# Will this change to a Trainium2 kernel pass its check?

The kernel runs 4 model parts in a row (deberta, vae, musicgen, opt350) on the 8 cores of one Trainium2 chip. It is written with Tile and Bass and kept as a source tree under src/, which a build step joins into one file. The check builds it, runs it in the instruction-level simulator with the race detector on, and compares the outputs with a reference. The source before the change passes.

## The change

~~~diff
--- a/src/common/norms.py
+++ b/src/common/norms.py
@@ -45,9 +45,10 @@
         self.env, self.x, self.tiles, self.n, self.eps, self.c, self.w = env, x, tiles, n, eps, c, w
     def _spread(self, v):
         return v.unsqueeze(1).to_broadcast([128, self.tiles, self.n])
+    def cast(self):
+        self.env.nc.scalar.copy(out=self.w[:], in_=self.x[:])
     def center(self):
         env, nc, n = self.env, self.env.nc, self.n
-        nc.scalar.copy(out=self.w[:], in_=self.x[:])
         ps = env.banks("a")[:, :n]
         for k in range(self.tiles):
             nc.tensor.matmul(ps, lhsT=env.consts.ones[:], rhs=self.w[:, k, :], start=k == 0, stop=k == self.tiles - 1)
@@ -55,19 +56,27 @@
         nc.vector.tensor_scalar_mul(mean[:], ps, 1.0 / (128 * self.tiles))
         nc.vector.tensor_tensor(out=self.c[:], in0=self.x[:], in1=self._spread(mean[:]), op=ALU.subtract)
         nc.vector.tensor_mul(out=self.w[:], in0=self.c[:], in1=self.c[:])
-    def scale(self, gain, bias, out):
+    def _each(self, v):
+        return v.unsqueeze(2).to_broadcast([128, self.tiles, self.n])
+    def root(self, gain):
         env, nc, n = self.env, self.env.nc, self.n
-        each = lambda v: v.unsqueeze(2).to_broadcast([128, self.tiles, n])
         ps = env.banks("a")[:n, 0:1]
         for k in range(self.tiles):
             nc.tensor.matmul(ps, lhsT=self.w[:, k, :], rhs=env.consts.ones[:, 0:1], start=k == 0, stop=k == self.tiles - 1)
-        v, diag = env.small((1,), F32, "cn_v")[:n], env.small((n,), F32, "cn_diag")[:n]
+        v, self.diag = env.small((1,), F32, "cn_v")[:n], env.small((n,), F32, "cn_diag")[:n]
         nc.vector.tensor_scalar(out=v, in0=ps, scalar1=1.0 / (128 * self.tiles), scalar2=self.eps, op0=ALU.mult, op1=ALU.add)
         rsqrt(env, v, 1)
-        nc.vector.tensor_mul(out=self.c[:], in0=self.c[:], in1=each(gain))
-        nc.vector.tensor_scalar_mul(diag, env.consts.identf[:n, :n], v)
+        nc.vector.tensor_mul(out=self.c[:], in0=self.c[:], in1=self._each(gain))
+        nc.vector.tensor_scalar_mul(self.diag, env.consts.identf[:n, :n], v)
+    def scale(self, bias, out):
+        env, nc, n = self.env, self.env.nc, self.n
         ps = env.banks("a")[:, :n]
-        nc.tensor.matmul(ps, lhsT=env.consts.onesf[:n, :], rhs=diag, start=True, stop=True)
+        nc.tensor.matmul(ps, lhsT=env.consts.onesf[:n, :], rhs=self.diag, start=True, stop=True)
         nc.vector.tensor_mul(out=self.c[:], in0=self.c[:], in1=self._spread(ps))
-        nc.vector.tensor_add(out=out, in0=self.c[:], in1=each(bias))
+        nc.vector.tensor_add(out=out, in0=self.c[:], in1=self._each(bias))
+    def run(self, gain, bias, out):
+        self.cast()
+        self.center()
+        self.root(gain)
+        self.scale(bias, out)
 
--- a/src/deberta/attention.py
+++ b/src/deberta/attention.py
@@ -102,9 +102,10 @@
             then()
         return store
     def store_b(ps):
-        src = forwards(ps[E:128, 0:512])
-        nc.vector.tensor_scalar_mul(send[E:128, 0:4, :], src, col(EVEN, E, 128))
-        nc.scalar.activation(out=send[E:128, 4:8, :], in_=src, func=ACT.Copy, scale=col(ODD, E, 128))
+        t = env.arena("d_qtmp")[:].rearrange("p (s t) -> p s t", s=4)[E:128]
+        nc.scalar.copy(out=t, in_=forwards(ps[E:128, 0:512]))
+        for half, mask in ((0, EVEN), (1, ODD)):
+            nc.gpsimd.tensor_scalar_mul(send[E:128, 4 * half : 4 * half + 4, :], t, col(mask, E, 128))
     def store_rest(ps):
         rows = lambda lo, hi, first, n: send_rest[lo:hi, first : first + n, :].rearrange("p s t -> p (s t)").rearrange("p (a b) -> p a b", b=128)
         nc.scalar.copy(out=rows(0, E, 0, 8), in_=forwards(ps[0:E, 0:256]))
--- a/src/deberta/mlp.py
+++ b/src/deberta/mlp.py
@@ -7,7 +7,7 @@
     def __init__(self, env, w, cols, vectors):
         self.env, self.w, self.cols, self.vectors = env, w, cols, vectors
         self.buf = lambda name: env.arena("dm_" + name)
-    def _product(self, terms, bias):
+    def _product(self, terms, bias, fill=lambda n: None):
         nc, one = self.env.nc, self.env.consts.row
         self.z, self.stats = [], RowStats(self.env, 128, 2)
         for h, at in enumerate(HALVES):
@@ -17,6 +17,8 @@
             for i, (lhs, rhs, col) in enumerate(mine):
                 out = ps[:, :384] if col is None else ps[:, col - at.start : col - at.start + 128]
                 nc.tensor.matmul(out, lhsT=lhs, rhs=rhs if col is not None else rhs[:, at], start=False, stop=i == len(mine) - 1)
+                if i % 6 == 5:
+                    fill(1)
             self.z.append(ps[:, :384])
             self.stats.add(h, ps[:, :384])
     def _normalize(self):
@@ -39,10 +41,10 @@
                     nc.tensor.matmul(ps[:, i * 128 : (i + 1) * 128], lhsT=self.w["up"][:, k, 128 * f : 128 * (f + 1)], rhs=self.x1t[:, k, :], start=k == 0, stop=k == KD - 1)
             for i, f in enumerate(range(f0, f0 + PER)):
                 nc.scalar.activation(out=self.hid[:, f, :], in_=ps[:, i * 128 : (i + 1) * 128], func=ACT.Gelu_apprx_tanh, bias=self.cols["b_up"][:, f : f + 1], scale=1.0)
-    def down(self):
+    def down(self, fill):
         terms = [(self.x1t[:, k, :], self.env.consts.ident[:], 128 * k) for k in range(KD)]
         terms += [(self.hid[:, k, :], self.w["down"][:, k, :], None) for k in range(KF)]
-        self._product(terms, 1)
+        self._product(terms, 1, fill)
         self._normalize()
     def result(self, out, ready):
         env, nc = self.env, self.env.nc
--- a/src/deberta/rest.py
+++ b/src/deberta/rest.py
@@ -13,9 +13,13 @@
         self.env.nc.vector.tensor_add(out=z[:], in0=ps[:, : KD * N].rearrange("p (k t) -> p k t", k=KD), in1=b)
     def _norm(self, z, which, out):
         norm = ColumnNorm(self.env, z, KD, N, EPS, self.buf("c"), self.buf("w"))
+        norm.cast()
+        yield ANY
         norm.center()
         yield ANY
-        norm.scale(self.cols[f"g_{which}"], self.cols[f"b_{which}"], out[:])
+        norm.root(self.cols[f"g_{which}"])
+        yield ANY
+        norm.scale(self.cols[f"b_{which}"], out[:])
     def _product(self, ps, j, terms):
         for i, (lhs, rhs) in enumerate(terms):
             self.env.nc.tensor.matmul(ps[:, N * j : N * (j + 1)], lhsT=lhs, rhs=rhs, start=i == 0, stop=i == len(terms) - 1)
--- a/src/opt350/layer.py
+++ b/src/opt350/layer.py
@@ -31,8 +31,7 @@
         nc.vector.tensor_add(out=z[:], in0=ps, in1=x[:])
         nc.vector.tensor_add(out=z[:], in0=z[:], in1=spread(self.v[bias], KD))
         n = ColumnNorm(self.env, z, KD, B, EPS, self.buf("c"), self.buf("w"))
-        n.center()
-        n.scale(self.v[f"g_{norm}"], self.v[f"b_{norm}"], out[:])
+        n.run(self.v[f"g_{norm}"], self.v[f"b_{norm}"], out[:])
     def attention(self, y2):
         env, nc = self.env, self.env.nc
         self.xt, got = self.buf("xT"), self.buf("all")
--- a/src/schedule.py
+++ b/src/schedule.py
@@ -57,8 +57,9 @@
     d.main.up()
     rest = Filler(env.tc)
     rest.add(d.rest.attention_output(d.mix_rest, d.own_rest))
+    d.main.down(rest.step)
     rest.drain()
-    d.main.down()
+    v.w.turn()
     v.share_first(d.main.t, d.cols["g_m"], d.cols["b_m"])
     rest.add(d.rest.mlp())
     d.main.result(v.xh[:, :, HALO : HALO + OWN], KC)
--- a/src/vae/layer.py
+++ b/src/vae/layer.py
@@ -15,7 +15,6 @@
     def prepare(self):
         env = self.env
         self.groups = Groups(env)
-        self.w.turn()
         self.edges, self.got = env.arena("v_edges"), env.arena("v_got1")
         env.nc.gpsimd.memset(self.edges[0:4, :], 0.0)
         self.x = Exchange(env, [self.got[:8], self.edges[0:4, :]], sems=2)
~~~

## Review

The change moves v.w.turn() from the VAE prepare into src/schedule.py, and runs the main down product before rest.drain(), with rest.step as a filler. The first question is in which order src/schedule.py issues these steps before the change.

~~~text
$ cat -n src/schedule.py | sed -n '1,80p'
1	from concourse.bass import MemoryType
2	from src.common.arena import Arena, Banks
3	from src.common.consts import Consts, buffers
4	from src.common.stream import Stream
5	from src.common.weave import Filler
6	from src.deberta import layer as deberta
7	from src.deberta.config import MAIN0, T
8	from src.deberta.plan import BUFFERS as DEBERTA
9	from src.musicgen import layer as musicgen
10	from src.musicgen.plan import BUFFERS as MUSICGEN
11	from src.opt350 import layer as opt350
12	from src.opt350.plan import BUFFERS as OPT350
13	from src.stages import STAGES
14	from src.vae import layer as vae
15	from src.vae.config import HALO, KC, OWN
16	from src.vae.plan import BUFFERS as VAE
17	SMALL_SLOTS = 4
18	ARENA_BYTES = 188 * 1024
19	ROLES = {
20	    "t": (0, 1, 2),
21	    "o": (2, 1, 1),
22	    "sb": (3, 1, 1),
23	    "sa": (4, 2, 2),
24	    "a": (2, 1, 2),
25	    "g": (2, 1, 1),
26	    "r": (3, 1, 1),
27	    "m": (4, 1, 4),
28	    "w": (4, 1, 4),
29	}
30	def run_all(env):
31	    tc = env.tc
32	    with (
33	        tc.tile_pool(name="small", bufs=SMALL_SLOTS) as small,
34	        tc.tile_pool(name="arena", bufs=1) as arena,
35	        tc.tile_pool(name="banks", bufs=1, space=MemoryType.PSUM) as banks,
36	        tc.manual_schedule(),
37	    ):
38	        env.small_pool = small
39	        env.arena = Arena(env, arena, [*buffers(STAGES[0], STAGES[-1]), *DEBERTA, *VAE, *MUSICGEN, *OPT350], STAGES, ARENA_BYTES)
40	        env.banks = Banks(banks, ROLES)
41	        stages(env)
42	def stages(env):
43	    d, v, m, o = deberta.Layer(env), vae.Layer(env), musicgen.Layer(env), opt350.Layer(env)
44	    env.stream = Stream(env)
45	    d.load_first()
46	    env.consts = Consts(env)
47	    env.consts.warm(env, 8)
48	    hold = env.stream.hold
49	    d.project()
50	    d.attend()
51	    hold(d.mix_main[:])
52	    v.w.convs()
53	    v.w.projections()
54	    m.weights.outputs()
55	    d.main.attention_output(d.mix_main, d.own_main)
56	    v.prepare()
57	    d.main.up()
58	    rest = Filler(env.tc)
59	    rest.add(d.rest.attention_output(d.mix_rest, d.own_rest))
60	    rest.drain()
61	    d.main.down()
62	    v.share_first(d.main.t, d.cols["g_m"], d.cols["b_m"])
63	    rest.add(d.rest.mlp())
64	    d.main.result(v.xh[:, :, HALO : HALO + OWN], KC)
65	    rest.step(2)
66	    hold(v.got[:8])
67	    m.weights.source()
68	    v.first(rest.step)
69	    rest.step(2)
70	    hold(v.got[:8])
71	    m.weights.projections()
72	    v.second(rest.step)
73	    rest.add(v.w.turn_keys(), first=True)
74	    rest.step(5)
75	    hold(v.all[:])
76	    m.weights.mlp()
77	    o.weights.early()
78	    y0_main = d.collect(d.main)
79	    v.attention(rest.step)
80	    m.take(v.odd_rows)
~~~

The lines answer the order: v.prepare at 56, up at 57, rest.drain at 60, then down at 61; ROLES gives "a" (2, 1, 2) and "m" (4, 1, 4). The next question is how Arena and Banks place tiles.

~~~text
$ cat -n src/common/arena.py | sed -n '1,80p'
1	from concourse import mybir
2	from src.common.env import F32
3	ALIGN = 32
4	class Buf:
5	    def __init__(self, name, cols, dtype, first, last, bufs=1):
6	        self.name, self.cols, self.dtype, self.bufs = name, tuple(cols), dtype, bufs
7	        self.first, self.last = first, last
8	        n = mybir.dt.size(dtype)
9	        for c in self.cols:
10	            n *= c
11	        self.slot = -(-n // ALIGN) * ALIGN
12	        self.size = self.slot * bufs
13	def place(bufs, stages, limit):
14	    at = {s: i for i, s in enumerate(stages)}
15	    span = {b.name: (at[b.first], at[b.last]) for b in bufs}
16	    assert len(span) == len(bufs), "two buffers share a name"
17	    order = sorted(bufs, key=lambda b: (-(b.size * (1 + span[b.name][1] - span[b.name][0])), -b.size, b.name))
18	    placed, offsets = [], {}
19	    for b in order:
20	        lo, hi = span[b.name]
21	        busy = sorted((o, o + n) for o, n, l, h in placed if l <= hi and lo <= h)
22	        offset = 0
23	        for a, z in busy:
24	            if a - offset >= b.size:
25	                break
26	            offset = max(offset, z)
27	        assert offset + b.size <= limit, f"no room for {b.name}: {b.size} bytes from {offset}, limit {limit}"
28	        placed.append((offset, b.size, lo, hi))
29	        offsets[b.name] = offset
30	    return offsets
31	def peaks(bufs, stages):
32	    at = {s: i for i, s in enumerate(stages)}
33	    return {s: sum(b.size for b in bufs if at[b.first] <= i <= at[b.last]) for i, s in enumerate(stages)}
34	class Arena:
35	    def __init__(self, env, pool, bufs, stages, limit):
36	        self.pool, self.env = pool, env
37	        self.bufs = {b.name: b for b in bufs}
38	        self.offsets = place(bufs, stages, limit)
39	        self.top = max(self.offsets[b.name] + b.size for b in bufs)
40	    def __call__(self, name):
41	        b = self.bufs[name]
42	        return self.pool.tile([128, *b.cols], b.dtype, name=name, offset=self.offsets[name], bufs=b.bufs)
43	class Banks:
44	    BANK = 2048
45	    def __init__(self, pool, roles):
46	        self.pool, self.roles = pool, roles
47	    def __call__(self, role, dtype=F32, cols=None):
48	        first, width, slots = self.roles[role]
49	        cols = cols or width * self.BANK // mybir.dt.size(dtype)
50	        return self.pool.tile([128, cols], dtype, name=f"ps_{role}", tag=f"ps_{role}", offset=first * self.BANK, bufs=slots)
~~~

The arena places a buffer by its stage span and Banks maps a role to fixed banks. This look asks how Filler in src/common/weave.py takes its steps, and what step(n) does with generators and with the value ANY.

~~~text
$ cat -n src/common/weave.py | sed -n '1,80p'
1	PE, ANY = "pe", "any"
2	class Filler:
3	    def __init__(self, tc):
4	        self.tc, self.queue, self.kind = tc, [], None
5	    def add(self, pieces, first=False):
6	        self.queue.insert(0 if first else len(self.queue), [pieces, next(pieces)])
7	    def step(self, n=1, kind=ANY):
8	        self.tc.no_sync_barrier()
9	        while n > 0 and self.queue and (kind == ANY or self.queue[0][1] == PE):
10	            n -= 1
11	            self.queue[0][1] = next(self.queue[0][0], None)
12	            if self.queue[0][1] is None:
13	                self.queue.pop(0)
14	        self.tc.no_sync_barrier()
15	    def drain(self):
16	        self.step(1 << 30)
~~~

Filler.step runs pieces between two no_sync_barrier calls. The question now is which tiles and banks src/deberta/rest.py uses in its attention output and mlp pieces.

~~~text
$ cat -n src/deberta/rest.py | sed -n '1,80p'
1	from src.common.env import ACT, ALU, BF
2	from src.common.norms import ColumnNorm
3	from src.common.weave import ANY, PE
4	from src.deberta.config import D, EPS, KD, KF, OWN_REST
5	N = OWN_REST
6	def at(j):
7	    return slice(128 * j, 128 * (j + 1))
8	class Rest:
9	    def __init__(self, env, w, cols):
10	        self.env, self.w, self.cols, self.buf = env, w, cols, lambda n: env.arena(f"dr_{n}")
11	    def _evacuate(self, ps, z, bias):
12	        b = self.cols[bias].unsqueeze(2).to_broadcast([128, KD, N])
13	        self.env.nc.vector.tensor_add(out=z[:], in0=ps[:, : KD * N].rearrange("p (k t) -> p k t", k=KD), in1=b)
14	    def _norm(self, z, which, out):
15	        norm = ColumnNorm(self.env, z, KD, N, EPS, self.buf("c"), self.buf("w"))
16	        norm.center()
17	        yield ANY
18	        norm.scale(self.cols[f"g_{which}"], self.cols[f"b_{which}"], out[:])
19	    def _product(self, ps, j, terms):
20	        for i, (lhs, rhs) in enumerate(terms):
21	            self.env.nc.tensor.matmul(ps[:, N * j : N * (j + 1)], lhsT=lhs, rhs=rhs, start=i == 0, stop=i == len(terms) - 1)
22	    def attention_output(self, mix, x):
23	        w, ident, ps = self.w["wo"], self.env.consts.ident, self.env.banks("r")
24	        for j in range(KD):
25	            if j % 2 == 0:
26	                yield PE
27	            self._product(ps, j, [(x[:N, at(j)], ident[:N, :N]), *((w[:, r, at(j)], mix[:, r, :]) for r in range(8))])
28	        yield ANY
29	        z, self.x1 = self.buf("z"), self.buf("x1T")
30	        self._evacuate(ps, z, "b_o")
31	        yield from self._norm(z, "a", self.x1)
32	    def mlp(self):
33	        env, nc, x1, hid = self.env, self.env.nc, self.x1, self.buf("hid")
34	        for f0 in range(0, KF, 4):
35	            yield PE
36	            ps = env.banks("m")
37	            for i in range(4):
38	                for k in range(KD):
39	                    nc.tensor.matmul(ps[:, N * i : N * (i + 1)], lhsT=self.w["up"][:, k, at(f0 + i)], rhs=x1[:, k, :], start=k == 0, stop=k == KD - 1)
40	            for i in range(4):
41	                f = f0 + i
42	                nc.scalar.activation(out=hid[:, f, :], in_=ps[:, N * i : N * (i + 1)], func=ACT.Gelu_apprx_tanh, bias=self.cols["b_up"][:, f : f + 1], scale=1.0)
43	        ps = env.banks("r")
44	        for j in range(KD):
45	            yield PE
46	            self._product(ps, j, [(env.consts.ident[:], x1[:, j, :]), *((self.w["down"][:, k, at(j)], hid[:, k, :]) for k in range(KF))])
47	        yield ANY
48	        z, yt = self.buf("z"), self.buf("yT")
49	        self._evacuate(ps, z, "b_down")
50	        yield from self._norm(z, "m", yt)
51	        yield ANY
52	        ps = env.banks("t", BF, D)
53	        for k in range(KD):
54	            nc.tensor.transpose(ps[:N, at(k)], yt[:, k, :], env.consts.ident[:])
55	        self.y = self.buf("y")
56	        nc.vector.tensor_copy(out=self.y[:N, :], in_=ps[:N, :])
~~~

The rest uses bank role "r" with env.banks("r") at line 23 and dr_ buffers z, x1T, c, w; the norm's new yields split cast, centre, root and scale. The question now is which banks, tiles and engines _product and _normalize use in src/deberta/mlp.py.

~~~text
$ cat -n src/deberta/mlp.py | sed -n '1,70p'
1	from src.common.env import ACT, BF
2	from src.common.norms import RowStats, gained_transpose, normalize_halves
3	from src.deberta.config import D, EPS, KD, KF
4	HALVES = (slice(0, 384), slice(384, 768))
5	PER = 4
6	class Main:
7	    def __init__(self, env, w, cols, vectors):
8	        self.env, self.w, self.cols, self.vectors = env, w, cols, vectors
9	        self.buf = lambda name: env.arena("dm_" + name)
10	    def _product(self, terms, bias):
11	        nc, one = self.env.nc, self.env.consts.row
12	        self.z, self.stats = [], RowStats(self.env, 128, 2)
13	        for h, at in enumerate(HALVES):
14	            ps = self.env.banks("a")
15	            nc.tensor.matmul(ps[:, :384], lhsT=one[0:1, :], rhs=self.vectors[0:1, bias, at], start=True, stop=False)
16	            mine = [t for t in terms if t[2] is None or at.start <= t[2] < at.stop]
17	            for i, (lhs, rhs, col) in enumerate(mine):
18	                out = ps[:, :384] if col is None else ps[:, col - at.start : col - at.start + 128]
19	                nc.tensor.matmul(out, lhsT=lhs, rhs=rhs if col is not None else rhs[:, at], start=False, stop=i == len(mine) - 1)
20	            self.z.append(ps[:, :384])
21	            self.stats.add(h, ps[:, :384])
22	    def _normalize(self):
23	        mean, rs = self.stats.finish(EPS)
24	        self.t = self.buf("t")
25	        normalize_halves(self.env, self.z, mean, rs, [self.t[:, at] for at in HALVES])
26	    def attention_output(self, mix, x):
27	        terms = [(self.env.consts.ident[:], x[:], None), *((mix[:, r, :], self.w["wo"][:, r, :], None) for r in range(8))]
28	        self._product(terms, 0)
29	        self._normalize()
30	        self.x1t = self.buf("x1T")
31	        gained_transpose(self.env, self.t, 128, KD, self.cols["g_a"], self.cols["b_a"], self.x1t)
32	    def up(self):
33	        nc = self.env.nc
34	        self.hid = self.buf("hid")
35	        for f0 in range(0, KF, PER):
36	            ps = self.env.banks("m")
37	            for i, f in enumerate(range(f0, f0 + PER)):
38	                for k in range(KD):
39	                    nc.tensor.matmul(ps[:, i * 128 : (i + 1) * 128], lhsT=self.w["up"][:, k, 128 * f : 128 * (f + 1)], rhs=self.x1t[:, k, :], start=k == 0, stop=k == KD - 1)
40	            for i, f in enumerate(range(f0, f0 + PER)):
41	                nc.scalar.activation(out=self.hid[:, f, :], in_=ps[:, i * 128 : (i + 1) * 128], func=ACT.Gelu_apprx_tanh, bias=self.cols["b_up"][:, f : f + 1], scale=1.0)
42	    def down(self):
43	        terms = [(self.x1t[:, k, :], self.env.consts.ident[:], 128 * k) for k in range(KD)]
44	        terms += [(self.hid[:, k, :], self.w["down"][:, k, :], None) for k in range(KF)]
45	        self._product(terms, 1)
46	        self._normalize()
47	    def result(self, out, ready):
48	        env, nc = self.env, self.env.nc
49	        gained_transpose(env, self.t[:, 128 * ready :], 128, KD - ready, self.cols["g_m"][:, ready:], self.cols["b_m"][:, ready:], out[:, ready:])
50	        ps = env.banks("t", BF, D)
51	        for k in range(KD):
52	            nc.tensor.transpose(ps[:, 128 * k : 128 * (k + 1)], out[:, k, :], env.consts.ident[:])
53	        self.y = self.buf("y")
54	        nc.scalar.copy(out=self.y[:], in_=ps[:])
~~~

Line 14 takes banks("a") per half and line 20 keeps both halves for _normalize; the rest's norm pieces may also take "a" meanwhile, and "r" at bank 3 overlaps "a". The question is which banks and small tiles src/common/norms.py takes, and when.

~~~text
$ cat -n src/common/norms.py | sed -n '1,80p'
1	from src.common.env import ACT, ALU, BF, F32
2	def rsqrt(env, v, cols, out=None):
3	    half = env.consts.minus_half[: v.shape[0], :].to_broadcast([v.shape[0], cols])
4	    env.nc.gpsimd.tensor_tensor(out=v if out is None else out, in0=v, in1=half, op=ALU.pow)
5	    return v if out is None else out
6	class RowStats:
7	    def __init__(self, env, rows, parts):
8	        self.env, self.rows = env, rows
9	        self.st = env.small((parts, 6), F32, "ln_st")
10	    def add(self, i, x):
11	        self.env.nc.vector.bn_stats(out=self.st[: self.rows, i, :], in_=x)
12	    def finish(self, eps):
13	        env, n = self.env, self.rows
14	        mv = env.small((2,), F32, "ln_mv")
15	        env.nc.vector.bn_aggr(out=mv[:n, :], in_=self.st[:n, :, :])
16	        v = env.small((1,), F32, "ln_v")
17	        env.nc.vector.tensor_scalar_add(v[:n, :], mv[:n, 1:2], eps)
18	        return mv[:n, 0:1], rsqrt(env, v[:n, :], 1)
19	def normalize(env, x, mean, rs, out):
20	    env.nc.vector.tensor_scalar(out=out, in0=x, scalar1=mean, scalar2=rs, op0=ALU.subtract, op1=ALU.mult)
21	def normalize_halves(env, halves, mean, rs, outs):
22	    rows = mean.shape[0]
23	    shift = env.small((1,), F32, "ln_shift")[:rows]
24	    env.nc.vector.scalar_tensor_tensor(out=shift, in0=mean, scalar=-1.0, in1=rs, op0=ALU.mult, op1=ALU.mult)
25	    normalize(env, halves[0], mean, rs, outs[0])
26	    env.nc.scalar.activation(out=outs[1], in_=halves[1], func=ACT.Identity, bias=shift, scale=rs)
27	def gained_transpose(env, t, rows, tiles, gain, bias, out, times=1):
28	    nc = env.nc
29	    cut = (3 * tiles + 4) // 5 if times == 1 else tiles // 2
30	    parts = [(env.banks("t", BF, n * rows), lo, n) for lo, n in ((0, cut), (cut, tiles - cut))]
31	    for ps, lo, n in parts:
32	        for k in range(n):
33	            nc.tensor.transpose(ps[:, k * rows : (k + 1) * rows], t[:rows, 128 * (lo + k) : 128 * (lo + k + 1)], env.consts.ident[:rows, :rows])
34	    for part, (ps, lo, n) in enumerate(parts):
35	        for rep in range(times):
36	            for k in range(n):
37	                i = tiles * rep + lo + k
38	                src, g, b = ps[:, k * rows : (k + 1) * rows], gain[:, i : i + 1], bias[:, i : i + 1]
39	                if part:
40	                    nc.scalar.activation(out=out[:, i, :], in_=src, func=ACT.Identity, bias=b, scale=g)
41	                else:
42	                    nc.vector.tensor_scalar(out=out[:, i, :], in0=src, scalar1=g, scalar2=b, op0=ALU.mult, op1=ALU.add)
43	class ColumnNorm:
44	    def __init__(self, env, x, tiles, n, eps, c, w):
45	        self.env, self.x, self.tiles, self.n, self.eps, self.c, self.w = env, x, tiles, n, eps, c, w
46	    def _spread(self, v):
47	        return v.unsqueeze(1).to_broadcast([128, self.tiles, self.n])
48	    def center(self):
49	        env, nc, n = self.env, self.env.nc, self.n
50	        nc.scalar.copy(out=self.w[:], in_=self.x[:])
51	        ps = env.banks("a")[:, :n]
52	        for k in range(self.tiles):
53	            nc.tensor.matmul(ps, lhsT=env.consts.ones[:], rhs=self.w[:, k, :], start=k == 0, stop=k == self.tiles - 1)
54	        mean = env.small((n,), F32, "cn_mean")
55	        nc.vector.tensor_scalar_mul(mean[:], ps, 1.0 / (128 * self.tiles))
56	        nc.vector.tensor_tensor(out=self.c[:], in0=self.x[:], in1=self._spread(mean[:]), op=ALU.subtract)
57	        nc.vector.tensor_mul(out=self.w[:], in0=self.c[:], in1=self.c[:])
58	    def scale(self, gain, bias, out):
59	        env, nc, n = self.env, self.env.nc, self.n
60	        each = lambda v: v.unsqueeze(2).to_broadcast([128, self.tiles, n])
61	        ps = env.banks("a")[:n, 0:1]
62	        for k in range(self.tiles):
63	            nc.tensor.matmul(ps, lhsT=self.w[:, k, :], rhs=env.consts.ones[:, 0:1], start=k == 0, stop=k == self.tiles - 1)
64	        v, diag = env.small((1,), F32, "cn_v")[:n], env.small((n,), F32, "cn_diag")[:n]
65	        nc.vector.tensor_scalar(out=v, in0=ps, scalar1=1.0 / (128 * self.tiles), scalar2=self.eps, op0=ALU.mult, op1=ALU.add)
66	        rsqrt(env, v, 1)
67	        nc.vector.tensor_mul(out=self.c[:], in0=self.c[:], in1=each(gain))
68	        nc.vector.tensor_scalar_mul(diag, env.consts.identf[:n, :n], v)
69	        ps = env.banks("a")[:, :n]
70	        nc.tensor.matmul(ps, lhsT=env.consts.onesf[:n, :], rhs=diag, start=True, stop=True)
71	        nc.vector.tensor_mul(out=self.c[:], in0=self.c[:], in1=self._spread(ps))
72	        nc.vector.tensor_add(out=out, in0=self.c[:], in1=each(bias))
~~~

ColumnNorm takes banks("a") at lines 51, 61 and 69, as Main._product does per half; whether the down product holds both slots when the norm pieces come depends on KF. The question is what KF, KD and OWN_REST are.

~~~text
$ cat -n src/deberta/config.py | sed -n '1,40p'
1	T, D, E, FF = 1280, 768, 64, 3072
2	KD, KF, RT = D // 128, FF // 128, T // 128
3	EPS = 1e-05
4	SCALE = 0.125
5	MAIN0, MAIN, REST = 256, 1024, 256
6	OWN_MAIN, OWN_REST = 128, 32
7	BIAS_W = 2559
~~~

KF is 24 and KD 6, so each half has 3 + 24 = 27 terms and 4 fill steps. This look asks what the docs say of tiles placed at an explicit offset, of slot rotation, and of releases and deadlock.

~~~text
$ grep -rnE 'manual_schedule|offset=|deadlock|release|rotat' docs
(library or docs, not printed)
~~~

The docs grep pointed to docs/trainium-docs/programming-models/02-tile.md, lines 29, 48, 184 and 246. The question is what the page says a first write waits for.

~~~text
$ cat -n docs/trainium-docs/programming-models/02-tile.md | sed -n '24,68p'
(library or docs, not printed)
~~~

Page 02-tile.md showed that a tile's first write waits for the last use of earlier tiles on its bytes. The question is when store_b runs, in src/deberta/attention.py.

~~~text
$ cat -n src/deberta/attention.py | sed -n '64,135p'
64	            ahead, following, now, behind = get(i + 2), get(i + 1), get(i), get(i - 1)
65	            if now:
66	                self.weights(now)
67	            if following:
68	                self.minimum(following)
69	            if ahead:
70	                self.scores(ahead, 0)
71	            if now or ending:
72	                bank = env.banks("t", BF)
73	            if now:
74	                early = self.turn(now, 0, SPLIT, bank)
75	            if ending:
76	                done = self.finish(bank, *ending[:2])
77	            if now:
78	                nc.vector.tensor_copy(out=now.pt[:, : 128 * SPLIT], in_=early)
79	            if ahead:
80	                self.scores(ahead, 1)
81	            if i in meanwhile:
82	                meanwhile[i]()
83	            if behind:
84	                nc.scalar.copy(out=behind.pt[:, 128 * SPLIT :], in_=behind.late)
85	                self.product(behind)
86	            if ending:
87	                ending[2](done)
88	                ending = None
89	            if now:
90	                now.late = self.turn(now, SPLIT, RT)
91	            if behind and behind.end:
92	                units, store = behind.end
93	                ending = (self.divide(len(units)), units, store)
94	def forwards(x):
95	    return x.rearrange("p (a b) -> p a b", b=128)[:, :, ::-1]
96	def batches(env, q, tables, send, send_rest, sent):
97	    ta, tb, tr = (tables[n] for n in "abr")
98	    nc, col = env.nc, env.consts.col
99	    def store_a(first, then=lambda: None):
100	        def store(ps):
101	            nc.scalar.copy(out=send[0:E, first : first + 4, :], in_=forwards(ps[0:E, 0:512]))
102	            then()
103	        return store
104	    def store_b(ps):
105	        src = forwards(ps[E:128, 0:512])
106	        nc.vector.tensor_scalar_mul(send[E:128, 0:4, :], src, col(EVEN, E, 128))
107	        nc.scalar.activation(out=send[E:128, 4:8, :], in_=src, func=ACT.Copy, scale=col(ODD, E, 128))
108	    def store_rest(ps):
109	        rows = lambda lo, hi, first, n: send_rest[lo:hi, first : first + n, :].rearrange("p s t -> p (s t)").rearrange("p (a b) -> p a b", b=128)
110	        nc.scalar.copy(out=rows(0, E, 0, 8), in_=forwards(ps[0:E, 0:256]))
111	        for half, mask in ((0, EVEN), (1, ODD)):
112	            nc.vector.tensor_scalar_mul(rows(E, 128, 4 * half, 4), forwards(ps[E:128, 256:384]), col(mask, E, 128))
113	    a = [Unit(0, q.a[:, MAIN0 + 128 * k : MAIN0 + 128 * (k + 1)], ta[:, 896 - 128 * k : 896 - 128 * k + T]) for k in range(8)]
114	    b = [Unit(1, q.b[:, 128 * k : 128 * (k + 1)], tb[:, 384 - 128 * k : 384 - 128 * k + T]) for k in range(4)]
115	    rest = [Unit(0, q.a[:, 128 * k : 128 * (k + 1)], ta[:, 1152 - 128 * k : 1152 - 128 * k + T]) for k in range(2)]
116	    return [(a[0:4], store_a(0)), (b, store_b), (a[4:8], store_a(4, sent)), ([*rest, Unit(1, q.b[:, 512:640], tr[:, 0:T])], store_rest)]
~~~

This look asks where d_qtmp is declared and used.

~~~text
$ grep -rnE 'd_qtmp|_qtmp|def turn|\.turn\(|dr_|v_turn' src
src/opt350/layer.py:16:        self.v.turn()
src/deberta/layer.py:40:        self.heads.turn()
src/deberta/project.py:28:        self.a, self.b, self.t = env.arena("d_qa"), env.arena("d_qb"), env.arena("d_qtmp")
src/deberta/plan.py:13:    Buf("d_qtmp", (512,), F32, "d_in", "d_att"),
src/deberta/plan.py:41:    *(Buf(f"dr_{n}", (KD, OWN_REST), t, "d_mlp", "v3") for n, t in (("z", F32), ("c", F32), ("w", BF), ("x1T", BF), ("yT", BF))),
src/deberta/plan.py:42:    Buf("dr_hid", (KF, OWN_REST), BF, "v1", "v3"),
src/deberta/plan.py:43:    Buf("dr_y", (D,), BF, "v2", "m1"),
src/deberta/rest.py:10:        self.env, self.w, self.cols, self.buf = env, w, cols, lambda n: env.arena(f"dr_{n}")
src/deberta/attention.py:32:    def turn(self, u, lo, hi, ps=None):
src/deberta/attention.py:74:                early = self.turn(now, 0, SPLIT, bank)
src/deberta/attention.py:90:                now.late = self.turn(now, SPLIT, RT)
src/musicgen/layer.py:24:        self.weights.cols.turn()
src/vae/layer.py:18:        self.w.turn()
src/vae/attention.py:24:def turn_rows(env, x, rows, which, engine=None):
src/vae/weights.py:21:    def turn_keys(self):
src/vae/weights.py:30:    def turn(self):
src/vae/weights.py:31:        self.cols.turn()
src/common/stream.py:40:    def turn(self):
~~~

The grep showed d_qtmp declared for stages d_in to d_att at src/deberta/plan.py line 13 and also taken in src/deberta/project.py line 28. The order of that use against store_b is not yet shown. The question is where src/deberta/layer.py calls the queries and the batches.

~~~text
$ cat -n src/deberta/layer.py | sed -n '1,80p'
1	from src.common.env import ACT
2	from src.common.exchange import Collect, Exchange
3	from src.deberta.attention import Attention, batches
4	from src.deberta.config import KD, MAIN0, OWN_MAIN, OWN_REST, T
5	from src.deberta.inputs import Inputs
6	from src.deberta.mlp import Main
7	from src.deberta.project import Keys, Queries, Values, transpose_tile
8	from src.deberta.rest import Rest
9	class Layer:
10	    def __init__(self, env):
11	        self.env = env
12	        self.inputs = Inputs(env)
13	    def load_first(self):
14	        inp, self.x, self.w = self.inputs, {}, {}
15	        inp.identify("act", "vector")
16	        self.bv, self.heads = inp.value_bias(), inp.head_vectors()
17	        for name, i, n in (("", 2, 1), ("v", 3, 1), ("", 4, 2), ("k", 6, 2), ("q", 8, 2), ("", 0, 2)):
18	            self.x |= inp.x_tiles(i, n)
19	            if name:
20	                self.w[name] = inp.head_columns(name)
21	        inp.identify("sync")
22	        self.tables = {n: inp.table(n) for n in "abr"}
23	    def load_rest(self):
24	        inp = self.inputs
25	        self.own_main, self.own_rest = inp.own_rows()
26	        self.mlp_w = {"wo": inp.output_weight()}
27	        self.cols, self.vectors = inp.vectors()
28	        self.mlp_w["up"], self.mlp_w["down"] = inp.mlp_weights()
29	    def project(self):
30	        env, inp = self.env, self.inputs
31	        xt = env.arena("d_xT")
32	        for i in (2, 3):
33	            transpose_tile(env, xt, i, self.x[i])
34	        inp.arrange(self.w["v"])
35	        v = Values(env, self.w["v"], self.bv, xt)
36	        v.add(2)
37	        for i in (4, 5):
38	            transpose_tile(env, xt, i, self.x[i])
39	            v.add(i - 1)
40	        self.heads.turn()
41	        inp.arrange(self.w["k"])
42	        k = Keys(env, self.w["k"], self.heads["k"], xt)
43	        self.q = Queries(env, self.w["q"], self.heads["q"], xt)
44	        k.add(256, 512)
45	        v.add(5)
46	        for i in (6, 7, 8, 9):
47	            transpose_tile(env, xt, i, self.x[i])
48	            if i == 6:
49	                inp.arrange(self.w["q"])
50	                self.q.first()
51	            else:
52	                v.add(i - 1)
53	        k.add(768, 512)
54	        for i in (0, 1):
55	            transpose_tile(env, xt, i, self.x[i])
56	            v.add(9 if i == 0 else 0)
57	        k.add(0, 256)
58	        inp.negate(self.tables["a"])
59	        self.q.second()
60	        v.add(1)
61	        self.kt, self.v = k.t, v.v
62	        for n in "br":
63	            inp.negate(self.tables[n])
64	    def attend(self):
65	        env = self.env
66	        att = Attention(env, self.kt, self.v)
67	        send, send_rest = env.arena("d_send"), env.arena("d_send_rest")
68	        self.mix_main, self.mix_rest = env.arena("d_mix"), env.arena("d_mix_rest")
69	        x = Exchange(env, [self.mix_main[:], self.mix_rest[:]], sems=2)
70	        self.load_rest()
71	        def sent():
72	            x.scatter(self.mix_main[:], send[:].rearrange("p s t -> p (s t)"), 0)
73	        att.run(batches(env, self.q, self.tables, send, send_rest, sent), {6: self.q.rest, 9: self.cols.turn})
74	        x.scatter(self.mix_rest[:], send_rest[:].rearrange("p s t -> p (s t)"), 1)
75	        x.close()
76	        self.main = Main(env, self.mlp_w, self.cols, self.vectors)
77	        self.rest = Rest(env, self.mlp_w, self.cols)
78	        env.nc.scalar.preload_act_table(ACT.Gelu_apprx_tanh)
79	    def collect(self, rows):
80	        n, lo, hi = (OWN_MAIN, MAIN0, T) if rows is self.main else (OWN_REST, 0, MAIN0)
~~~

src/deberta/layer.py line 73 runs q.rest at index 6; store_b runs at index 9, when unit 7's batch ends, so d_qtmp's earlier use precedes it. Does the check stop at the third tile of role "a"?

## Verdict

1. The change runs the rest's attention_output as filler inside Main.down. Before, rest.drain() at src/schedule.py line 60 finished those pieces before down took a bank.
2. Each half has 3 + 24 = 27 terms, so fill(1) runs at i = 5, 11, 17, 23. The four steps of half 0 run the three product pairs, then evacuation and cast. The first step of half 1, at i = 5, runs norm.center.
3. Role "a" is (2, 1, 2): two slots, banks 2 and 3. At that step both halves hold one. center takes a third (src/common/norms.py line 51), and its matmul precedes terms 6 to 26 of half 1 on PE.
4. A tile's first write waits for the last use of earlier tiles there. Half 0 is last read at norms.py line 25, with statistics that need half 1's bn_stats, hence PE's later matmuls. Half 1 is also unfinished. Under the manual order either slot closes a cycle.
5. If half 0 takes bank 3, it also collides with the open "r" tile (bank 3), whose products come later on PE: again a cycle.
6. d_qtmp spans d_in to d_att; q.rest (index 6) precedes store_b (index 9): closed.
7. Heaviest risk: step 4. The build likely refuses with a deadlock.

Forecast: deadlock.

## The check

~~~text
tile_stack_deberta_vae_musicgen_opt350.py: 37 modules, 1796 lines
E   concourse.bass_interp.DeadlockException: Deadlock detected!
E   Tile ps_a_1547 (needed by I-1548, InstMatmult from src/common/norms.py:54) is waiting for a slot of tag 'ps_a' (without tag= or offset=, a tile's tag is its name) of pool 'banks' (bufs=2); all of that tag's slots are held by ps_a_1440, ps_a_1538.
E   If the tiles on a line above must be live at the same time, raise bufs= for their tag or give some of them another tag.
E   If tiles on the same bytes must be live at the same time, give one of them other bytes, for example with offset= or a larger ring window.
Core 0 deadlocked waiting for tile slot ps_a_1547 (space=PSUM, bytes=262144, tag=Some("ps_a_banks_101")) in I-1548
(cores stuck: [0]; every core's waits and its program are in check.log)
1 failed
~~~

## Finding the cause

The output answers yes: ps_a_1547 at src/common/norms.py line 54 finds both slots held by ps_a_1440 and ps_a_1538. The question now is where later steps of the rest run, from line 62 of src/schedule.py on.

~~~text
$ cat -n src/schedule.py | sed -n '54,115p'
54	    m.weights.outputs()
55	    d.main.attention_output(d.mix_main, d.own_main)
56	    v.prepare()
57	    d.main.up()
58	    rest = Filler(env.tc)
59	    rest.add(d.rest.attention_output(d.mix_rest, d.own_rest))
60	    d.main.down(rest.step)
61	    rest.drain()
62	    v.w.turn()
63	    v.share_first(d.main.t, d.cols["g_m"], d.cols["b_m"])
64	    rest.add(d.rest.mlp())
65	    d.main.result(v.xh[:, :, HALO : HALO + OWN], KC)
66	    rest.step(2)
67	    hold(v.got[:8])
68	    m.weights.source()
69	    v.first(rest.step)
70	    rest.step(2)
71	    hold(v.got[:8])
72	    m.weights.projections()
73	    v.second(rest.step)
74	    rest.add(v.w.turn_keys(), first=True)
75	    rest.step(5)
76	    hold(v.all[:])
77	    m.weights.mlp()
78	    o.weights.early()
79	    y0_main = d.collect(d.main)
80	    v.attention(rest.step)
81	    m.take(v.odd_rows)
82	    rest.drain()
83	    v.all_rows()
84	    y0_main.store()
85	    m.source()
86	    hold(m.got[:])
87	    o.weights.output()
88	    m.self_attention(9)
89	    y0_rest = d.collect(d.rest)
90	    hold(m.all[:])
91	    o.weights.mlp()
92	    m.cross_attention(9)
93	    y0_rest.store()
94	    y1_all = v.collect()
95	    m.mlp_first()
96	    o.keys()
97	    y1_all.store()
98	    y2 = m.mlp_second()
99	    o.attention(y2)
100	    m.store()
101	    o.mlp()
~~~

The question here is which banks are open in src/vae/attention.py.

~~~text
$ cat -n src/vae/attention.py | sed -n '1,80p'
1	from src.common.env import ACT, ALU, AX, BF, F32
2	from src.common.products import columns_product
3	from src.vae.config import C, KC, OWN, SCALE
4	def transposed_product(env, w, h, evacuate):
5	    for o in range(KC):
6	        evacuate(o, columns_product(env, w, h, KC, OWN, slice(128 * o, 128 * (o + 1))))
7	def add_column(env, out, ps, column, o):
8	    if o % 2:
9	        env.nc.scalar.activation(out=out, in_=ps, func=ACT.Identity, bias=column, scale=1.0)
10	    else:
11	        env.nc.vector.tensor_scalar(out=out, in0=ps, scalar1=column, scalar2=None, op0=ALU.add)
12	def queries(env, w, h, a):
13	    nc, qt, q2, b_q = env.nc, env.arena("v_qT"), env.arena("v_q2T"), w.cols["b_q"]
14	    neg = env.small((KC,), F32, "v_nega")
15	    nc.vector.tensor_scalar_mul(neg[:], a[:], -SCALE)
16	    transposed_product(env, w.w["q"], h, lambda o, ps: add_column(env, qt[:, o, :], ps, b_q[:, o : o + 1], o))
17	    def scaled(o, ps):
18	        if o % 2:
19	            nc.scalar.activation(out=q2[:, o, :], in_=ps, func=ACT.Copy, scale=neg[:, o : o + 1])
20	        else:
21	            nc.vector.tensor_scalar_mul(q2[:, o, :], ps, neg[:, o : o + 1])
22	    transposed_product(env, w.w["kT"], qt, scaled)
23	    return q2
24	def turn_rows(env, x, rows, which, engine=None):
25	    for r in which:
26	        ps = env.banks("t", BF, C)
27	        for k in range(KC):
28	            env.nc.tensor.transpose(ps[:, 128 * k : 128 * (k + 1)], x[:, k // 2, r, k % 2, :], env.consts.ident[:])
29	        if (engine or "av"[r % 2]) == "a":
30	            env.nc.scalar.copy(out=rows[:, r, :], in_=ps[:])
31	        else:
32	            env.nc.vector.tensor_copy(out=rows[:, r, :], in_=ps[:])
33	def weights(env, q2, x):
34	    nc = env.nc
35	    low = env.small((2,), F32, "v_low")
36	    halves = []
37	    for h in range(2):
38	        ps = env.banks("m")
39	        for k in range(KC):
40	            nc.tensor.matmul(ps[:], lhsT=q2[:, k, :], rhs=x[:, k // 2, 4 * h : 4 * h + 4, k % 2, :], start=k == 0, stop=k == KC - 1)
41	        nc.vector.tensor_reduce(out=low[:, h : h + 1], in_=ps[:], axis=AX.X, op=ALU.min)
42	        halves.append(ps)
43	    lowest = env.small((1,), F32, "v_lowest")
44	    nc.vector.tensor_tensor(out=lowest[:], in0=low[:, 0:1], in1=low[:, 1:2], op=ALU.min)
45	    p, total = env.arena("v_p"), env.small((2,), F32, "v_total")
46	    for h, ps in enumerate(halves):
47	        nc.scalar.activation(out=p[:, 512 * h : 512 * (h + 1)], in_=ps[:], func=ACT.Exp, bias=lowest[:], scale=-1.0, accum_out=total[:, h : h + 1])
48	    return p, total
49	def attend(env, w, p, total, rows, a, b):
50	    nc, ident, pt, o = env.nc, env.consts.ident, env.arena("v_pT"), env.banks("g")
51	    for h in range(2):
52	        ps = env.banks("t", BF, 512)
53	        for r in range(4):
54	            nc.tensor.transpose(ps[:, 128 * r : 128 * (r + 1)], p[:, 512 * h + 128 * r : 512 * h + 128 * (r + 1)], ident[:])
55	        nc.vector.tensor_copy(out=pt[:, 4 * h : 4 * h + 4, :], in_=ps[:].rearrange("p (r t) -> p r t", r=4))
56	    for r in range(8):
57	        nc.tensor.matmul(o[:], lhsT=pt[:, r, :], rhs=rows[:, r, :], start=r == 0, stop=r == 7)
58	    inv = env.small((1,), F32, "v_inv")
59	    nc.vector.tensor_tensor(out=inv[:], in0=total[:, 0:1], in1=total[:, 1:2], op=ALU.add)
60	    nc.vector.reciprocal(inv[:], inv[:])
61	    m, mt, vt, b_v = env.arena("v_mix"), env.arena("v_mixT"), env.arena("v_vT"), w.cols["b_v"]
62	    nc.vector.tensor_scalar_mul(m[:, 0:256], o[:, 0:256], inv[:])
63	    nc.scalar.activation(out=m[:, 256:512], in_=o[:, 256:512], func=ACT.Copy, scale=inv[:])
64	    for h in range(2):
65	        ps = env.banks("t", BF, 256)
66	        for i in range(2):
67	            k = 2 * h + i
68	            nc.tensor.transpose(ps[:, 128 * i : 128 * (i + 1)], m[:, 128 * k : 128 * (k + 1)], ident[:])
69	        for i in range(2):
70	            k = 2 * h + i
71	            src, ak, bk = ps[:, 128 * i : 128 * (i + 1)], a[:, k : k + 1], b[:, k : k + 1]
72	            if h:
73	                nc.scalar.activation(out=mt[:, k, :], in_=src, func=ACT.Identity, bias=bk, scale=ak)
74	            else:
75	                nc.vector.tensor_scalar(out=mt[:, k, :], in0=src, scalar1=ak, scalar2=bk, op0=ALU.mult, op1=ALU.add)
76	    transposed_product(env, w.w["v"], mt, lambda o, ps: add_column(env, vt[:, o, :], ps, b_v[:, o : o + 1], o))
77	    return vt
~~~

The question here is at which points src/vae/layer.py calls fill in second and attention, and with how many steps.

~~~text
$ cat -n src/vae/layer.py | sed -n '58,125p'
58	        self.x.close()
59	    def second(self, fill):
60	        env, nc, c, half = self.env, self.env.nc, self.w.cols, self.w.half
61	        a, b = self.groups.scale_shift(self.got, half["g_r2"], half["b_r2"])
62	        fill(1, PE)
63	        self.got, self.all = env.arena("v_got3"), env.arena("v_all")
64	        self.x = Exchange(env, [self.got[:8], self.all[:]], sems=3)
65	        self.x2, xb = env.arena("v_x2"), env.arena("v_x2b")
66	        silu = Silu(env, self.y, a, b, env.arena("v_h2"), OWN + 2)
67	        env.consts.warm(env, 4)
68	        silu.start(1, self.ends)
69	        nc.scalar.preload_act_table(ACT.Exp)
70	        def evacuate(o, ps):
71	            nc.vector.scalar_tensor_tensor(out=self.x2[:, o, :], in0=ps, scalar=c["b_c2c"][:, o : o + 1], in1=self.own[:, o, :], op0=ALU.add, op1=ALU.add)
72	            nc.scalar.copy(out=xb[:, o, :], in_=self.x2[:, o, :])
73	        convolve(env, self.w.taps[1], silu, OWN, evacuate)
74	        halves = [(self.all[:, i].rearrange("p r k t -> p r (k t)"), xb[:, 2 * i : 2 * i + 2, :].rearrange("p k t -> p (k t)")) for i in range(2)]
75	        self.x.gather(*halves[0], 1)
76	        self._share(self.x2, 3)
77	        self.x.gather(*halves[1], 2)
78	        self.x.close()
79	    def attention(self, fill):
80	        env, nc, c = self.env, self.env.nc, self.w.cols
81	        rows = env.arena("v_rows")
82	        turn_rows(env, self.all, rows, range(5), "a")
83	        a, b = self.groups.scale_shift(self.got, c["g_at"], c["b_at"])
84	        h = env.arena("v_h3")
85	        for k in range(KC):
86	            if k % 2:
87	                nc.scalar.activation(out=h[:, k, :], in_=self.x2[:, k, :], func=ACT.Identity, bias=b[:, k : k + 1], scale=a[:, k : k + 1])
88	            else:
89	                nc.vector.tensor_scalar(out=h[:, k, :], in0=self.x2[:, k, :], scalar1=a[:, k : k + 1], scalar2=b[:, k : k + 1], op0=ALU.mult, op1=ALU.add)
90	        q = queries(env, self.w, h, a)
91	        turn_rows(env, self.all, rows, range(5, 8), "v")
92	        p, total = weights(env, q, self.all)
93	        fill(2, PE)
94	        mt = attend(env, self.w, p, total, rows, a, b)
95	        self.y3 = env.arena("v_y3")
96	        transposed_product(env, self.w.w["o"], mt, lambda o, ps: nc.vector.scalar_tensor_tensor(out=self.y3[:, o, :], in0=ps, scalar=c["b_o"][:, o : o + 1], in1=self.x2[:, o, :], op0=ALU.add, op1=ALU.add))
97	    def odd_rows(self, out):
98	        env = self.env
99	        ps = env.banks("t", BF, C)
100	        for k in range(KC):
101	            env.nc.tensor.transpose(ps[0:64, 128 * k : 128 * (k + 1)], self.y3[:, k, 1::2], env.consts.ident[:])
102	        env.nc.vector.tensor_copy(out=out, in_=ps[0:64, :])
103	    def all_rows(self):
104	        env, self.out = self.env, self.env.arena("v_y")
105	        ps = env.banks("t", BF, C)
106	        for k in range(KC):
107	            env.nc.tensor.transpose(ps[:, 128 * k : 128 * (k + 1)], self.y3[:, k, :], env.consts.ident[:])
108	        env.nc.scalar.copy(out=self.out[:], in_=ps[:])
109	    def collect(self):
110	        return Collect(self.env, "y1_rows", self.out[:], self.env.outs[1], OWN)
~~~

The question here is which files in src/ name ColumnNorm, so that a role given to it reaches every user.

~~~text
$ grep -rnE 'ColumnNorm|\.center\(|\.scale\(|banks\("(w|m)"|KC.*=|_norm\(' src
src/opt350/layer.py:3:from src.common.norms import ColumnNorm
src/opt350/layer.py:29:    def _norm(self, z, ps, x, bias, norm, out):
src/opt350/layer.py:33:        n = ColumnNorm(self.env, z, KD, B, EPS, self.buf("c"), self.buf("w"))
src/opt350/layer.py:49:        self._norm(self.buf("z"), self._tiles("o", got, KD, KD), self.xt, "b_o", "a", self.x1)
src/opt350/layer.py:61:        self._norm(self.buf("z2"), total, self.x1, "b_down", "m", yt)
src/opt350/attention.py:33:    ps = env.banks("m")
src/opt350/attention.py:56:    o = env.banks("m")
src/deberta/mlp.py:38:            ps = self.env.banks("m")
src/deberta/project.py:11:    ps = env.banks("m")
src/deberta/project.py:62:        ps = self.env.banks("m")
src/deberta/rest.py:2:from src.common.norms import ColumnNorm
src/deberta/rest.py:14:    def _norm(self, z, which, out):
src/deberta/rest.py:15:        norm = ColumnNorm(self.env, z, KD, N, EPS, self.buf("c"), self.buf("w"))
src/deberta/rest.py:18:        norm.center()
src/deberta/rest.py:22:        norm.scale(self.cols[f"b_{which}"], out[:])
src/deberta/rest.py:35:        yield from self._norm(z, "a", self.x1)
src/deberta/rest.py:40:            ps = env.banks("m")
src/deberta/rest.py:54:        yield from self._norm(z, "m", yt)
src/musicgen/layer.py:90:            ps = env.banks("m")
src/vae/config.py:2:KC = C // 128
src/vae/layer.py:44:            nc.vector.tensor_add(out=self.xh[:, 0:KC, at : at + 2], in0=m[:, :, src : src + 2], in1=spread(self.bias, 2))
src/vae/groups.py:26:        nc.tensor.matmul(ps[:8, : 2 * KC], lhsT=self.sum[:], rhs=mv[:], start=True, stop=True)
src/vae/groups.py:37:        rsqrt(env, t, KC, out=sq)
src/vae/groups.py:39:        nc.tensor.matmul(ps[:, : 2 * KC], lhsT=self.spread[:8, :], rhs=total.rearrange("p k m -> p (k m)"), start=True, stop=True)
src/vae/conv.py:3:    banks = [env.banks("m") for _ in range(KC)]
src/vae/conv.py:8:                env.nc.tensor.matmul(banks[o][:, :width], lhsT=taps[j][:, k, 128 * o : 128 * (o + 1)], rhs=silu.h[:, k, j : j + width], start=k == 0 and j == 0, stop=k == KC - 1 and j == 2)
src/vae/attention.py:38:        ps = env.banks("m")
src/common/products.py:10:    ps = ps if ps is not None else env.banks("m")[:, :n]
src/common/products.py:15:    ps = ps if ps is not None else env.banks("m")[:n, : cols.stop - cols.start]
src/common/products.py:20:    ps = env.banks("m")[:, :cols]
src/common/consts.py:45:        ps = env.banks("w")
src/common/heads.py:12:        lo, ps = slice(E * h, E * (h + 1)), env.banks("m")
src/common/heads.py:28:    o = env.banks("m")
src/common/norms.py:43:class ColumnNorm:
src/common/norms.py:79:        self.center()
src/common/norms.py:81:        self.scale(bias, out)
~~~

The lines at src/deberta/rest.py show that each norm starts after its product was evacuated. Giving ColumnNorm role "m" in its three bank lines also moves the norms of src/opt350/layer.py. The question is whether any "m" tile stays open across the calls of _norm there.

~~~text
$ cat -n src/opt350/layer.py | sed -n '14,70p'
14	    def keys(self):
15	        self.v = self.weights.v
16	        self.v.turn()
17	        self.kt = transpose_keys(self.env, self.weights.kp)
18	        self.tables = constants(self.env)
19	    def _new_token(self, name, w, bias, scale=1.0):
20	        t = self.buf(name)
21	        ps = columns_product(self.env, self.w[w], self.xt, KD, B)
22	        self.env.nc.vector.tensor_scalar(out=t[:], in0=ps, scalar1=self.v[bias], scalar2=scale, op0=ALU.add, op1=ALU.mult)
23	        return t
24	    def _tiles(self, w, x, steps, tiles):
25	        ps = self.env.banks("a")
26	        for n in range(tiles):
27	            columns_product(self.env, self.w[w], x, steps, B, slice(128 * n, 128 * (n + 1)), ps[:, B * n : B * (n + 1)])
28	        return ps[:, : tiles * B].rearrange("p (k b) -> p k b", k=tiles)
29	    def _norm(self, z, ps, x, bias, norm, out):
30	        nc = self.env.nc
31	        nc.vector.tensor_add(out=z[:], in0=ps, in1=x[:])
32	        nc.vector.tensor_add(out=z[:], in0=z[:], in1=spread(self.v[bias], KD))
33	        n = ColumnNorm(self.env, z, KD, B, EPS, self.buf("c"), self.buf("w"))
34	        n.run(self.v[f"g_{norm}"], self.v[f"b_{norm}"], out[:])
35	    def attention(self, y2):
36	        env, nc = self.env, self.env.nc
37	        self.xt, got = self.buf("xT"), self.buf("all")
38	        x = Exchange(env, [got[:]])
39	        ps = env.banks("t", BF, D)
40	        for k in range(KD):
41	            nc.tensor.transpose(ps[:, 128 * k : 128 * (k + 1)], y2[:, 128 * k : 128 * (k + 1)], env.consts.ident[:])
42	        nc.vector.tensor_copy(out=self.xt[:], in_=ps[:].rearrange("p (k t) -> p k t", k=KD)[:, :, FIRST_ROW : FIRST_ROW + B])
43	        qt = self._new_token("qT", "q", "b_q", -SCALE)
44	        kn, vn = self._new_token("kn", "k", "b_k"), self._new_token("vn", "v", "b_v")
45	        mt = attend(env, self.tables, qt, kn, vn, self.kt, self.weights.vp)
46	        self.x1 = self.buf("x1")
47	        x.gather(got[:], mt[:])
48	        x.close()
49	        self._norm(self.buf("z"), self._tiles("o", got, KD, KD), self.xt, "b_o", "a", self.x1)
50	    def mlp(self):
51	        env, nc = self.env, self.env.nc
52	        up, hid, part, parts = self.buf("u"), self.buf("hid"), self.buf("part"), self.buf("parts")
53	        x = Exchange(env, [parts[:]])
54	        nc.vector.tensor_add(out=up[:], in0=self._tiles("up", self.x1, KD, KF), in1=spread(self.v["b_up"], KF))
55	        nc.vector.tensor_scalar_max(hid[:], up[:], 0.0)
56	        nc.vector.tensor_copy(out=part[:].rearrange("p (k b) -> p k b", k=KD), in_=self._tiles("down", hid, KF, KD))
57	        x.gather(parts[:], part[:])
58	        x.close()
59	        yt, y = self.buf("yT"), self.buf("y")
60	        total = sum_parts(env, parts, KD * B).rearrange("p (k b) -> p k b", k=KD)
61	        self._norm(self.buf("z2"), total, self.x1, "b_down", "m", yt)
62	        ps = env.banks("t", BF, D)
63	        for k in range(KD):
64	            nc.tensor.transpose(ps[:B, 128 * k : 128 * (k + 1)], yt[:, k, :], env.consts.ident[:])
65	        nc.vector.tensor_copy(out=y[:B, :], in_=ps[:B, :])
66	        nc.sync.dma_start(out=env.outs[3], in_=y[:B, :])
~~~

In src/opt350/layer.py both _norm calls first add their PSUM input into z (line 31), then call run, and that input is not read again after the addition. The question is whether the check passes once ColumnNorm takes role "m" in its three bank lines.

The message names ps_a_1547, first written by the matmul at src/common/norms.py line 54 in ColumnNorm.center, and says ps_a_1440 and ps_a_1538 hold both slots of "ps_a". These are likely the two halves of Main.down: each takes banks("a") in _product, and self.z keeps both until _normalize. The change put down(rest.step) before rest.drain() at src/schedule.py line 60 and calls fill(1) at i = 5, 11, 17, 23. The fourth step ends after cast; the fifth, at i = 5 of half 1, is norm.center, which wants a third "a" tile. Its matmul stands on PE before the rest of half 1, while the halves are freed after half 1's bn_stats. The new fill in down set the cycle off.

~~~diff
--- a/src/common/norms.py
+++ b/src/common/norms.py
@@ -49,7 +49,7 @@
         self.env.nc.scalar.copy(out=self.w[:], in_=self.x[:])
     def center(self):
         env, nc, n = self.env, self.env.nc, self.n
-        ps = env.banks("a")[:, :n]
+        ps = env.banks("m")[:, :n]
         for k in range(self.tiles):
             nc.tensor.matmul(ps, lhsT=env.consts.ones[:], rhs=self.w[:, k, :], start=k == 0, stop=k == self.tiles - 1)
         mean = env.small((n,), F32, "cn_mean")
@@ -60,7 +60,7 @@
         return v.unsqueeze(2).to_broadcast([128, self.tiles, self.n])
     def root(self, gain):
         env, nc, n = self.env, self.env.nc, self.n
-        ps = env.banks("a")[:n, 0:1]
+        ps = env.banks("m")[:n, 0:1]
         for k in range(self.tiles):
             nc.tensor.matmul(ps, lhsT=self.w[:, k, :], rhs=env.consts.ones[:, 0:1], start=k == 0, stop=k == self.tiles - 1)
         v, self.diag = env.small((1,), F32, "cn_v")[:n], env.small((n,), F32, "cn_diag")[:n]
@@ -70,7 +70,7 @@
         nc.vector.tensor_scalar_mul(self.diag, env.consts.identf[:n, :n], v)
     def scale(self, bias, out):
         env, nc, n = self.env, self.env.nc, self.n
-        ps = env.banks("a")[:, :n]
+        ps = env.banks("m")[:, :n]
         nc.tensor.matmul(ps, lhsT=env.consts.onesf[:n, :], rhs=self.diag, start=True, stop=True)
         nc.vector.tensor_mul(out=self.c[:], in0=self.c[:], in1=self._spread(ps))
         nc.vector.tensor_add(out=out, in0=self.c[:], in1=self._each(bias))
~~~

The check likely passes. ColumnNorm takes its three products from role "m" in banks 4 to 7, whose Gelu readers in up come before down, so both down halves may keep their "a" slots until _normalize. The "r" tile is evacuated before half 1 starts. The arithmetic is the same.

~~~text
tile_stack_deberta_vae_musicgen_opt350.py: 37 modules, 1796 lines
Relative error of output 0 in the simulator: 3.900e-03
Relative error of output 1 in the simulator: 4.738e-03
Relative error of output 2 in the simulator: 5.710e-03
Relative error of output 3 in the simulator: 1.149e-02
1 passed
~~~

The fix was run again with one part left out at a time (lines of the changed kernel):
- src/common/norms.py:52: needed; without it: E   concourse.bass_interp.DeadlockException: Deadlock detected!
- src/common/norms.py:63: needed; without it: E   concourse.bass_interp.DeadlockException: Deadlock detected!
- src/common/norms.py:73: needed; without it: E   concourse.bass_interp.DeadlockException: Deadlock detected!

## Why

Main._product in src/deberta/mlp.py now calls fill(1); by the step count the fifth call, at i = 5 of half 1, issues ColumnNorm.center. It takes a third tile of role "a", which has two slots. The build stopped: ps_a_1547, needed by the matmul at src/common/norms.py line 54, found both slots held by ps_a_1440 and ps_a_1538. By the source these are likely the halves of down: _normalize reads both after bn_stats of half 1, whose remaining matmuls are written behind center's. With the three norm products on role "m" the check passed; leaving any one on "a" gave a deadlock again.

In these runs the norm of the rest's attention_output on "a" held when drained before down took its halves, and failed when issued between half 1's matmuls, where it held on "m".

Read before the verdict: src/schedule.py:1-80, src/common/arena.py:1-80, src/common/weave.py:1-80, src/deberta/rest.py:1-80, src/deberta/mlp.py:1-70, src/common/norms.py:1-80, src/deberta/config.py:1-40, docs/trainium-docs/programming-models/02-tile.md:24-68, src/deberta/attention.py:64-135, src/deberta/layer.py:1-80.
